# Will this change to a Trainium2 kernel pass its check?

The kernel runs 3 model parts in a row (wavlm, owsm, tinymoe) on the 8 cores of one Trainium2 chip. It is written with Tile and Bass and kept as a source tree under src/, which a build step joins into one file. The check builds it, runs it in the instruction-level simulator with the race detector on, and compares the outputs with a reference. The source before the change passes.

## The change

~~~diff
--- a/src/schedule.py
+++ b/src/schedule.py
@@ -69,9 +69,9 @@
     o_attention.queries_keys(ctx)
     w_handover.send(ctx, 1)
     o_attention.attend(ctx, {
-        0: [o_attention.values], 1: [gate.statistics], 2: [gate.normalise], 3: [gate.turn],
-        4: [lambda w: gate.convolve(w, 0)], 5: [lambda w: gate.product(w, 0), lambda w: gate.convolve(w, 1)],
-        6: [lambda w: gate.product(w, 1)]})
+        0: [gate.statistics, o_attention.values], 1: [gate.normalise, gate.turn],
+        2: [lambda w: gate.convolve(w, 0), lambda w: gate.product(w, 0)],
+        3: [lambda w: gate.convolve(w, 1), lambda w: gate.product(w, 1)]})
     gate.send(ctx, 0)
     gate.send(ctx, 1)
     o_attention.send_head(ctx, 0)
~~~

## Review

The diff moves gate.statistics, gate.normalise, gate.turn, gate.convolve and gate.product to earlier keys of the o_attention.attend dictionary, and puts gate.statistics ahead of o_attention.values at key 0. This look reads src/schedule.py around the hunk. What runs before and after attend, and which memory contexts stand open there?

~~~text
$ cat -n src/schedule.py | sed -n '30,100p'
30	    ctx.exchange.open(["w_mixr"], 1)
31	    w_loads.first(ctx, stream)
32	    w_loads.second(ctx, stream)
33	    o_loads.vectors(ctx, stream)
34	    t_loads.vectors(ctx, stream)
35	    consts.keep_warm(ctx, 7, 12)
36	    project.turn_x(ctx)
37	    consts.keep_warm(ctx, 7, 6)
38	    project.qkv(ctx)
39	    w_attention.attend(ctx, {half: [lambda w, half=half: project.values(w, half)] for half in range(2)})
40	    w_attention.scatter_mix(ctx)
41	    ctx.exchange.close()
42	    ctx.nc.scalar.preload_act_table(ACT.Gelu_apprx_tanh)
43	    z = mixout.begin(ctx)
44	    sent = mixout.widen(ctx)
45	    constants.columns(ctx)
46	    w_loads.third(ctx, stream, sent)
47	    z, chunks = mixout.project(ctx, z)
48	    o_loads.weights(ctx, stream)
49	    consts.keep_warm(ctx, 7, 7)
50	    mixout.first_norm(ctx, z, chunks)
51	    mixout.residual(ctx)
52	    constants.diagonals(ctx)
53	    ffn.second_norm(ctx, 1, ffn.both(ctx, 1, (6, 7), (2, 3)))
54	def owsm(ctx, stream):
55	    ctx.exchange.open(EARLY, 9)
56	    gate.clear_pads(ctx)
57	    constants.own_rows(ctx)
58	    norm_in.normalise_own(ctx)
59	    products = constants.bias_products(ctx)
60	    feed = ffn.up(ctx, 0)
61	    constants.folded_sums(ctx, *products)
62	    constants.folded_gains(ctx)
63	    t_loads.tables(ctx)
64	    norm_in.turn(ctx)
65	    constants.folded_attention_gain(ctx)
66	    t_loads.cache(ctx, stream, "k", ctx.rows_arrived)
67	    local_in.gate(ctx)
68	    local_in.product_half(ctx)
69	    o_attention.queries_keys(ctx)
70	    w_handover.send(ctx, 1)
71	    o_attention.attend(ctx, {
72	        0: [o_attention.values], 1: [gate.statistics], 2: [gate.normalise], 3: [gate.turn],
73	        4: [lambda w: gate.convolve(w, 0)], 5: [lambda w: gate.product(w, 0), lambda w: gate.convolve(w, 1)],
74	        6: [lambda w: gate.product(w, 1)]})
75	    gate.send(ctx, 0)
76	    gate.send(ctx, 1)
77	    o_attention.send_head(ctx, 0)
78	    o_attention.send_head(ctx, 1)
79	    ctx.exchange.close()
80	    output.clear(ctx)
81	    ctx.exchange.open(LATE, 14, "late")
82	    constants.folded_mid_gain(ctx)
83	    branch.local_out(ctx)
84	    merge.convolve(ctx, 1)
85	    consts.keep_warm(ctx, 7, 3)
86	    branch.attention_out(ctx)
87	    merge.convolve(ctx, 0)
88	    merge.project(ctx)
89	    w_handover.store(ctx, 1)
90	    x2 = merge.begin(ctx)
91	    merge.total(ctx, x2)
92	    t_loads.weights(ctx, stream, norm_mid.run(ctx, x2))
93	    rows = ffn.down(feed, (2, 3), (6, 7))
94	    mlp.up(ctx)
95	    turned = norm.begin(ctx)
96	    mlp.down(ctx)
97	    ffn.second_norm(ctx, 0, rows)
98	    w_handover.send(ctx, 0)
99	    cache.turn(ctx, ctx.arena.banks(3, 1), range(0, 8))
100	    return turned
~~~

Lines 69 to 78 of src/schedule.py show o_attention.attend followed by gate.send and o_attention.send_head, with ctx.exchange opened at line 55 and closed at 79. The gate name of the diff points to src/owsm/gate.py if the package name owsm holds. What do statistics, normalise, turn, convolve and product allocate, read and write?

~~~text
$ cat -n src/owsm/gate.py | sed -n '1,80p'
1	from src.common.ctx import ALU, BF16, F32
2	from src.common.exchange import GATHER
3	from src.common.matmul import accumulate, affine, transpose
4	from src.owsm.config import EPS, HALF, PAD, TAPS, TOKENS, TT
5	def clear_pads(ctx):
6	    ctx.nc.gpsimd.memset(ctx.new("o_ut")[:], 0.0)
7	    ctx.nc.gpsimd.memset(ctx.new("o_pair")[:], 0.0)
8	def statistics(work):
9	    ctx, nc, flags, small = work.ctx, work.nc, work.flags, work.ctx["o_stats"]
10	    for t in range(TT):
11	        last = nc.vector.bn_aggr(small[:, 2 * t : 2 * t + 2], ctx["o_gsr"][:, :, 6 * t : 6 * t + 6])
12	    r, var = small[:, 8 : 8 + TT], small[:, 1 : 2 * TT : 2]
13	    shifted = nc.gpsimd.tensor_scalar(r, var, 1.0, EPS, ALU.mult, ALU.add)
14	    flags.hold(shifted, flags.set("aggregated", last))
15	    root = nc.gpsimd.tensor_tensor(r, r, ctx["minus_half"][:, 0:TT], ALU.pow)
16	    flags.set("root", flags.hold(root, flags.set("shifted", shifted)))
17	    flags.finish("aggregated", ctx["o_gsr"])
18	    flags.finish("root", ctx["minus_half"])
19	def normalise(work):
20	    ctx, nc, flags, small = work.ctx, work.nc, work.flags, work.ctx["o_stats"]
21	    gn = ctx.new("o_gn")
22	    for t in range(TT):
23	        out = nc.vector.tensor_scalar(gn[:, t, :], ctx["o_gate"][:, t, :], small[:, 2 * t : 2 * t + 1], small[:, 8 + t : 9 + t], ALU.subtract, ALU.mult)
24	        if t == 0:
25	            flags.hold(out, ("root", 1))
26	    flags.set("normalised", out)
27	    flags.finish("normalised", small, ctx["o_gate"])
28	def turn(work):
29	    ctx, nc, flags = work.ctx, work.nc, work.flags
30	    ut, chan = ctx["o_ut"], ctx["o_chan32"]
31	    flags.wait(nc.tensor, ("normalised", 1))
32	    for i, side in enumerate(("dve", "act")):
33	        ps = work.spare[i][:].bitcast(BF16)[:, 0:TOKENS].rearrange("p (t x) -> p t x", t=TT)
34	        for t in range(TT):
35	            last = transpose(nc, ps[:, t, :], ctx["o_gn"][:, t, i:HALF:2], ctx["ident"][:])
36	        turned = flags.set("gate_in", last)
37	        dst = ut[:, i, PAD : PAD + TOKENS].rearrange("p (t x) -> p t x", t=TT)
38	        out = affine(nc, side, dst, ps, chan[:, 0, i : i + 1], chan[:, 1, i : i + 1])
39	        flags.set(f"{side}_gate", flags.hold(out, turned))
40	        flags.finish(f"{side}_gate", chan, ut)
41	    flags.finish("gate_in", ctx["o_gn"], ctx["ident"])
42	def convolve(work, i):
43	    ctx, nc, flags = work.ctx, work.nc, work.flags
44	    flags.wait(nc.tensor, (("dve_gate", "act_gate")[i], 1))
45	    taps = [(ctx["o_diag"][:, i, j, :], ctx["o_ut"][:, i, j : j + TOKENS]) for j in range(TAPS)]
46	    flags.set("conv", accumulate(nc, work.spare[i][:], taps))
47	    flags.finish("conv", ctx["o_diag"], ctx["o_ut"])
48	def product(work, i):
49	    ctx, nc, flags, ps, au = work.ctx, work.nc, work.flags, work.spare[i], work.ctx.new(f"o_au{i}")
50	    flags.set(f"product{i}", flags.hold(nc.vector.tensor_tensor(au[:], ps[:], ctx["o_at"][:, i, :], ALU.mult), ("conv", i + 1)))
51	    flags.finish(f"product{i}", au, ps, ctx["o_at"])
52	def send(ctx, i):
53	    ctx.exchange.send(ctx["o_aur"][:, i, :, :], ctx[f"o_au{i}"][:], GATHER)
~~~

In src/owsm/gate.py turn and convolve write work.spare[0] and work.spare[1], normalise allocates o_gn, product allocates o_au0 and o_au1, and orders come from named flags. The attend of the diff belongs to o_attention, so src/owsm/attention.py follows. What are the spare banks, what does values write, and how are hooks handed on?

~~~text
$ cat -n src/owsm/attention.py | sed -n '1,75p'
1	from src.common.attend import MIX, Attention
2	from src.common.ctx import ALU, BF16, F32
3	from src.common.exchange import GATHER
4	from src.common.matmul import accumulate, affine, transpose
5	from src.owsm.config import HEAD, HEADS, KT, SCALE, TOKENS, TT
6	from src.owsm.constants import B_K, B_Q, B_V
7	def queries_keys(ctx):
8	    nc, h, w, b = ctx.nc, ctx["o_h"], ctx["o_wqkv"], ctx["o_bcols"]
9	    banks = ctx.arena.banks(1, 2)
10	    qps, kps = (banks.take((128, TOKENS), F32, n) for n in "qk")
11	    for i, ps in enumerate((qps, kps)):
12	        accumulate(nc, ps[:], [(w[:, i, k, :], h[:, k, :]) for k in range(KT)])
13	    nc.vector.tensor_scalar(ctx.new("o_qt")[:], qps[:], b[:, B_Q : B_Q + 1], SCALE, ALU.add, ALU.mult)
14	    affine(nc, "act", ctx.new("o_kt")[:], kps[:], bias=b[:, B_K : B_K + 1])
15	    nc.gpsimd.memset(ctx.new("o_v")[:], 1.0)
16	def values(work):
17	    ctx, nc, flags, h, w, v = work.ctx, work.nc, work.flags, work.ctx["o_h"], work.ctx["o_wqkv"], work.ctx["o_v"]
18	    ps = work.spare[0]
19	    for t in range(TT):
20	        mm = accumulate(nc, ps[:, 128 * t : 128 * (t + 1)], [(h[:, k, 128 * t : 128 * (t + 1)], w[:, 2, k, :]) for k in range(KT)])
21	    out = affine(nc, "act", v[:, :, :, 0:HEAD], ps[:].rearrange("p (t h e) -> p t h e", t=TT, e=HEAD))
22	    flags.set("values", flags.hold(out, flags.set("v_in", mm)))
23	    flags.finish("v_in", h, w)
24	    flags.finish("values", v)
25	def tiles(ctx):
26	    mix, rel, v = ctx.new("o_mix"), ctx["o_rel"], ctx["o_v"]
27	    for h in range(HEADS):
28	        rows = slice(HEAD * h, HEAD * (h + 1))
29	        for j in range(TT):
30	            first = 128 * (TT - 1 - j)
31	            yield dict(q=ctx["o_qt"][rows, 128 * j : 128 * (j + 1)], k=ctx["o_kt"][rows, :], bias=rel[:, h, first : first + TOKENS],
32	                       v=[v[:, r, h, :] for r in range(TT)], out=mix[:, j, rows])
33	def turned_view(bank):
34	    return bank[:].bitcast(BF16)[:, 0:TOKENS].rearrange("p (t x) -> p t x", t=TT)
35	def turn_head(work, h):
36	    ctx, nc, flags, rows = work.ctx, work.nc, work.flags, slice(HEAD * h, HEAD * (h + 1))
37	    mixt = ctx.new(f"o_mixt{h}")
38	    ps = turned_view(work.spare[h])
39	    flags.wait(nc.tensor, (f"product{h}", 1))
40	    for i in (TT * h + TT - 2, TT * h + TT - 1):
41	        flags.wait(nc.tensor, work.written[i])
42	    for j in range(TT):
43	        last = transpose(nc, ps[rows, j, :], ctx["o_mix"][:, j, rows], ctx["ident"][:])
44	    turned = flags.set("head", last)
45	    out = affine(nc, "dve", mixt[rows, :], ps[rows].rearrange("p j t -> p (j t)"), bias=ctx["o_bcols"][rows, B_V : B_V + 1])
46	    flags.set(f"head{h}", flags.hold(out, turned))
47	    flags.finish(f"head{h}", mixt, work.spare[h], ctx["o_bcols"])
48	    flags.finish("head", ctx["o_mix"], ctx["ident"])
49	def send_head(ctx, h):
50	    rows = slice(HEAD * h, HEAD * (h + 1))
51	    ctx.exchange.send(ctx["o_mixr"][rows], ctx[f"o_mixt{h}"][rows, :], GATHER)
52	def attend(ctx, gate_steps):
53	    ctx.new("o_stats")
54	    inputs = [ctx[n] for n in ("o_qt", "o_kt", "o_rel", "o_v")]
55	    work = Attention(ctx, "o", list(tiles(ctx)), inputs, ctx["o_mix"], ((0, 1, 2), (3, 4), (5,)),
56	                     "aggregated shifted root normalised gate_in dve_gate act_gate conv product0 product1 head head0 head1")
57	    work.spare = [ctx.arena.bank(b, (128, TOKENS), F32, "spare") for b in (6, 7)]
58	    between = {step: [*more] for step, more in gate_steps.items()}
59	    for h in range(HEADS):
60	        between.setdefault(TT * (h + 1) - 1 + MIX, []).append(lambda w, h=h: turn_head(w, h))
61	    work.run(between)
~~~

In src/owsm/attention.py values writes bank 6 as work.spare[0] at line 20 and the Act side reads it at line 21, under the flag values; gate.turn writes the same spare[0] after waiting for normalised. Lines 1 and 55 point to src/common/attend.py. Where do hooks stand in each step, and which tensor wait consumes values?

~~~text
$ cat -n src/common/attend.py | sed -n '1,80p'
1	from src.common.ctx import BF16, F32
2	from src.common.matmul import accumulate, affine, transpose
3	from src.common.softmax import exp_rows, minus_max
4	from src.common.sync import Flags
5	TURN, MIX = 2, 3
6	SIDES = ("dve", "act")
7	class Attention:
8	    def __init__(self, ctx, name, tiles, inputs, out, banks, more=""):
9	        arena, self.ctx, self.nc, self.work = ctx.arena, ctx, ctx.nc, tiles
10	        self.keys = tiles[0]["k"].shape[-1]
11	        self.kt = self.keys // 128
12	        s, t, o = banks
13	        self.s = [arena.bank(b, (128, self.keys), F32, "s") for b in s]
14	        self.t = [arena.bank(b, (128, self.kt, 128), BF16, "pt") for b in t]
15	        self.o = [arena.bank(b, (128, 65), F32, "o") for b in o]
16	        self.p = [ctx.new(f"{name}_p{i}") for i in range(3)]
17	        self.pt = [ctx.new(f"{name}_pt{i}") for i in range(3)]
18	        self.soft = ctx.new(f"{name}_soft")
19	        self.flags = Flags(ctx, "scored maximum exp turned dve act mixed inverse dve_out act_out v_in values " + more)
20	        self.inputs, self.out, self.copied, self.written = inputs, out, {}, {}
21	    def col(self, c, i):
22	        at = c * len(self.work) + i
23	        return self.soft[:, at : at + 1]
24	    def scores(self, i):
25	        w, s, flags = self.work[i], self.s[i % len(self.s)], self.flags
26	        scored = flags.set("scored", accumulate(self.nc, s[:], [(self.ctx["flip"][:], w["bias"]), (w["q"], w["k"])]))
27	        flags.set("maximum", flags.hold(minus_max(self.nc, self.col(0, i), s[:]), scored))
28	    def exp(self, i):
29	        flags, p = self.flags, self.p[i % 3]
30	        flags.set("exp", flags.hold(exp_rows(self.nc, p[:], self.s[i % len(self.s)][:], self.col(0, i)), ("maximum", i + 1)))
31	    def turn(self, i):
32	        flags, p, ps, pt = self.flags, self.p[i % 3], self.t[i % 2], self.pt[i % 3]
33	        flags.wait(self.nc.tensor, ("exp", i + 1))
34	        for r in range(self.kt):
35	            last = transpose(self.nc, ps[:, r, :], p[:, 128 * r : 128 * (r + 1)], self.ctx["ident"][:])
36	        side, turned = SIDES[i % 2], flags.set("turned", last)
37	        self.copied[i] = flags.set(side, flags.hold(affine(self.nc, side, pt[:], ps[:]), turned))
38	    def mix(self, i):
39	        flags, w, pt, o = self.flags, self.work[i], self.pt[i % 3], self.o[i % len(self.o)]
40	        if i == 0:
41	            flags.wait(self.nc.tensor, ("values", flags.counts["values"]))
42	        flags.wait(self.nc.tensor, self.copied[i])
43	        if i >= len(self.o):
44	            flags.wait(self.nc.tensor, self.written[i - len(self.o)])
45	        mixed = flags.set("mixed", accumulate(self.nc, o[:], [(pt[:, r, :], w["v"][r]) for r in range(self.kt)]))
46	        inverse = flags.set("inverse", flags.hold(self.nc.vector.reciprocal(self.col(1, i), o[:, 64:65]), mixed))
47	        side = SIDES[1 - i % 2]
48	        out = affine(self.nc, side, w["out"], o[:, 0:64], scale=self.col(1, i))
49	        self.written[i] = flags.set(f"{side}_out", flags.hold(out, inverse))
50	    def run(self, between=None):
51	        n, flags, done = len(self.work), self.flags, {}
52	        with self.ctx.tc.tile_critical(name="attend", done=done):
53	            for i in range(n + MIX):
54	                if i < n:
55	                    self.scores(i)
56	                if 0 <= i - TURN < n:
57	                    self.turn(i - TURN)
58	                if 0 <= i - MIX < n:
59	                    self.mix(i - MIX)
60	                if i < n:
61	                    self.exp(i)
62	                for more in (between or {}).get(i, ()):
63	                    more(self)
64	            flags.finish("scored", self.ctx["flip"], *self.inputs)
65	            flags.finish("exp", *self.s)
66	            flags.finish("turned", *self.p)
67	            flags.finish("mixed", self.ctx["ident"], *self.pt, *self.inputs)
68	            for side in SIDES:
69	                flags.finish(side, *self.t)
70	                flags.finish(f"{side}_out", self.out, self.soft, *self.o)
71	            flags.done(done)
~~~

src/common/attend.py lines 53 to 63 run scores, turn, mix, exp and then the hooks, and line 41 puts the values wait in mix(0) at step 3, so the gate.turn hook at step 1 now comes before it. Line 4 points to src.common.sync. What do hold, wait, set and finish of Flags really emit?

~~~text
$ grep -rnE . src/common/sync.py
1:class Flags:
2:    def __init__(self, ctx, names):
3:        names, pool = names.split(), ctx.semaphores
4:        pool += [ctx.tc.alloc_semaphore(f"flag{i}") for i in range(len(pool), len(names))]
5:        self.sems = dict(zip(names, pool))
6:        self.counts = dict.fromkeys(self.sems, 0)
7:        self.tiles = {n: [] for n in self.sems}
8:    def set(self, name, instruction):
9:        instruction.then_inc(self.sems[name], 1)
10:        self.counts[name] += 1
11:        return name, self.counts[name]
12:    def wait(self, engine, event):
13:        name, value = event
14:        engine.wait_ge(self.sems[name], value)
15:    def hold(self, instruction, event):
16:        name, value = event
17:        instruction.wait_op(self.sems[name], value, "sem-ge")
18:        return instruction
19:    def finish(self, name, *tiles):
20:        self.tiles[name] += [t[:] for t in tiles]
21:    def done(self, into):
22:        for name, sem in self.sems.items():
23:            if self.counts[name]:
24:                into[(sem, self.counts[name])] = self.tiles[name]
~~~

The steps of src/common/attend.py leave open the count of steps and the memory of the tiles that normalise and product allocate in src/owsm/gate.py. This look searches src for o_gn, o_au, o_wqkv, o_stats, o_mixt and the sizes of src/owsm/config.py. Where do these tiles lie, and what are HEADS, TT and TOKENS?

~~~text
$ grep -rnE 'o_gn|o_au|"o_wqkv|"o_stats|o_mixt|^(HEADS|TT|TOKENS|HEAD|KT|HALF|TAPS|PAD)\b|^[A-Z, ]+ = .*(TOKENS|HEADS)' src
src/tinymoe/config.py:4:KT = KT_A + KT_B
src/wavlm/config.py:1:TOKENS, DIM, HIDDEN = 1024, 768, 3072
src/wavlm/config.py:3:SLICE = HEADS * HEAD
src/wavlm/config.py:4:KT = DIM // 128
src/wavlm/config.py:5:TT = BLOCK // 128
src/wavlm/config.py:13:HALF = 64
src/schedule.py:24:EARLY, LATE = "w_all1 o_nr o_gsr o_mixr o_aur".split(), "o_mgr o_n2r o_x2r o_first o_mdr w_all0 o_all t_partr".split()
src/owsm/config.py:2:TOKENS, DIM, WIDE = 384, 1024, 2048
src/owsm/config.py:3:HEADS, HEAD = 2, 64
src/owsm/config.py:5:KT = DIM // 128
src/owsm/config.py:6:TT = TOKENS // 128
src/owsm/config.py:10:HALF = 256
src/owsm/config.py:11:TAPS, PAD = 9, 4
src/owsm/constants.py:36:    nc, win, wqkv, mup = ctx.nc, ctx["o_win"], ctx["o_wqkv"], ctx["o_wmup"]
src/owsm/constants.py:58:    scale_rows(ctx.nc, "dve", ctx["o_wqkv"][:].rearrange("p i k n -> p k i n"), gain(ctx, "g_a")[1])
src/owsm/gate.py:9:    ctx, nc, flags, small = work.ctx, work.nc, work.flags, work.ctx["o_stats"]
src/owsm/gate.py:20:    ctx, nc, flags, small = work.ctx, work.nc, work.flags, work.ctx["o_stats"]
src/owsm/gate.py:21:    gn = ctx.new("o_gn")
src/owsm/gate.py:35:            last = transpose(nc, ps[:, t, :], ctx["o_gn"][:, t, i:HALF:2], ctx["ident"][:])
src/owsm/gate.py:41:    flags.finish("gate_in", ctx["o_gn"], ctx["ident"])
src/owsm/gate.py:49:    ctx, nc, flags, ps, au = work.ctx, work.nc, work.flags, work.spare[i], work.ctx.new(f"o_au{i}")
src/owsm/gate.py:53:    ctx.exchange.send(ctx["o_aur"][:, i, :, :], ctx[f"o_au{i}"][:], GATHER)
src/owsm/plan.py:8:        Buf("o_wqkv", (128, 3, KT, 128), BF16, load, "o_attn"),
src/owsm/plan.py:46:        Buf("o_stats", (128, 16), F32, "o_attn", "o_attn"),
src/owsm/plan.py:49:        *(Buf(f"o_mixt{h}", (128, TOKENS), BF16, "o_attn", "o_branch") for h in range(HEADS)),
src/owsm/plan.py:51:        Buf("o_gn", (128, TT, HALF), BF16, "o_attn", "o_attn"),
src/owsm/plan.py:53:        *(Buf(f"o_au{i}", (128, TOKENS), BF16, "o_attn", "o_branch") for i in range(2)),
src/owsm/plan.py:54:        Buf("o_aur", (128, 2, 8, TOKENS), BF16, "w_hand", "o_branch"),
src/owsm/attention.py:8:    nc, h, w, b = ctx.nc, ctx["o_h"], ctx["o_wqkv"], ctx["o_bcols"]
src/owsm/attention.py:17:    ctx, nc, flags, h, w, v = work.ctx, work.nc, work.flags, work.ctx["o_h"], work.ctx["o_wqkv"], work.ctx["o_v"]
src/owsm/attention.py:37:    mixt = ctx.new(f"o_mixt{h}")
src/owsm/attention.py:51:    ctx.exchange.send(ctx["o_mixr"][rows], ctx[f"o_mixt{h}"][rows, :], GATHER)
src/owsm/attention.py:53:    ctx.new("o_stats")
src/owsm/loads.py:32:        stream.load("o_wqkv", by_partition(ins[f"owsm_w_{k}"]), lambda t, i=i: t[:, i, :, :])
src/owsm/branch.py:11:    accumulate(ctx.nc, ps[:], [(ctx["o_wout"][:, r, i, :], ctx["o_aur"][:, i, r, :]) for i in range(2) for r in range(8)])
~~~

src/common/sync.py shows Flags emitting only the named increments and waits, with finish merely listing tiles for the end; the search gives TT 3 and HEADS 2, so six work items, and lets o_gn and the o_au tiles begin in phase o_attn. Line 3 of gate.py and line 4 of attention.py point to src/common/matmul.py, and line 3 of src/common/attend.py to src/common/softmax.py, for the engines. Which engines do affine, transpose and accumulate use?

~~~text
$ grep -rnE 'def |nc\.|return|if ' src/common/matmul.py
2:def accumulate(nc, out, pairs, start=True, stop=True):
5:        done = nc.tensor.matmul(out, lhsT, rhs, start=start and i == 0, stop=stop and i == last)
6:    return done
7:def transpose(nc, out, in_, ident):
8:    return nc.tensor.transpose(out, in_, ident)
9:def affine(nc, engine, out, in_, scale=None, bias=None):
10:    tensor = nc.gpsimd if engine == "pool" else nc.vector
11:    if engine == "act":
12:        if scale is None and bias is None:
13:            return nc.scalar.copy(out, in_)
14:        return nc.scalar.activation(out, in_, ACT.Identity, bias=0.0 if bias is None else bias, scale=1.0 if scale is None else scale)
15:    if scale is None and bias is None:
16:        return tensor.tensor_copy(out, in_)
17:    if bias is None:
18:        return tensor.tensor_scalar(out, in_, scale, None, ALU.mult)
19:    if scale is None:
20:        return tensor.tensor_scalar(out, in_, bias, None, ALU.add)
21:    return tensor.tensor_scalar(out, in_, scale, bias, ALU.mult, ALU.add)
~~~

The Flags lines left no hidden order, so an order between the ACT read in values and the tensor write in gate.turn could still come through the maximum, exp or root chain. src/common/attend.py line 3 imports exp_rows and minus_max from src.common.softmax. On which engine does minus_max run, and can it carry an order from the ACT engine at step 1?

~~~text
$ cat -n src/common/softmax.py | sed -n '1,40p'
1	from src.common.ctx import ACT, ALU, AXIS
2	def minus_max(nc, out, scores):
3	    return nc.vector.tensor_reduce(out, scores, AXIS.X, ALU.max, negate=True)
4	def exp_rows(nc, out, scores, neg_max, row_sum=None):
5	    return nc.scalar.activation(out, scores, ACT.Exp, bias=neg_max, scale=1.0, accum_out=row_sum)
~~~

The grep named src/owsm/plan.py lines 46, 51 and 53 for o_stats, o_gn and the o_au tiles; the allocations of o_gn and the o_au tiles move earlier within attend. This look reads the plan for neighbours with phases that end or begin around o_attn. Which tiles of the critical section share phases with o_gn or o_au?

~~~text
$ cat -n src/owsm/plan.py | sed -n '1,70p'
1	from src.common.arena import Buf
2	from src.common.ctx import BF16, F32
3	from src.owsm.config import DIM, HALF, HEAD, HEADS, KT, MERGE_TAPS, OWN, PAD, TAPS, TOKENS, TT
4	def bufs():
5	    load = "w_out"
6	    return [
7	        Buf("o_win", (128, KT, 2 * HALF), BF16, load, "o_local"),
8	        Buf("o_wqkv", (128, 3, KT, 128), BF16, load, "o_attn"),
9	        Buf("o_wo", (128, 8, 128), BF16, load, "o_branch"),
10	        Buf("o_wout", (128, 8, 2, 128), BF16, load, "o_branch"),
11	        Buf("o_wmerge", (128, 2, DIM), BF16, load, "o_merge"),
12	        Buf("o_wmup", (128, KT, 256), BF16, load, "o_mup"),
13	        Buf("o_wmdown", (128, 2, DIM), BF16, load, "o_mdown"),
14	        Buf("o_rel", (128, HEADS, 640), BF16, load, "o_attn"),
15	        Buf("o_rows", (16, 128), BF16, "w_load", "w_hand"),
16	        Buf("o_cols", (128, 16), F32, "w_load", "o_mup"),
17	        Buf("o_gains", (128, 6, KT), BF16, "w_load", "o_mid"),
18	        Buf("o_gains32", (128, 6, KT), F32, "w_out", "o_mid"),
19	        Buf("o_bin", (128, 2), BF16, "w_load", "w_hand"),
20	        Buf("o_chan", (128, 2, 2), BF16, "w_load", "w_up"),
21	        Buf("o_chan32", (128, 2, 2), F32, "w_out", "o_attn"),
22	        Buf("o_bcols", (128, 7), F32, "w_hand", "o_mup"),
23	        Buf("o_brow", (1, 2, HALF), BF16, "w_hand", "o_local"),
24	        Buf("o_taps", (TAPS, HALF), BF16, "w_load", "w_up"),
25	        Buf("o_mtaps", (2 * MERGE_TAPS, 128), BF16, "w_load", "w_up"),
26	        Buf("o_tapcols", (128, 2 * TAPS + 2 * MERGE_TAPS), F32, "w_out", "w_up"),
27	        Buf("o_diag", (128, 2, TAPS, 128), BF16, "w_up", "o_attn"),
28	        Buf("o_mdiag", (128, 2, MERGE_TAPS, 128), BF16, "w_up", "o_merge"),
29	        Buf("o_bgate", (1, HALF), BF16, "w_load", "w_hand"),
30	        Buf("o_bmerge", (1, DIM), BF16, "w_load", "o_merge"),
31	        Buf("o_bmdown", (1, DIM), BF16, "w_load", "t_out"),
32	        Buf("o_own", (64, OWN), BF16, "w_hand", "o_merge"),
33	        Buf("o_small", (128, 128), F32, "w_hand", "o_mid"),
34	        Buf("o_n", (64, DIM), BF16, "w_hand", "w_hand"),
35	        Buf("o_nr", (128, TT, DIM), BF16, "w_hand", "o_local"),
36	        Buf("o_h", (128, KT, TOKENS), BF16, "o_local", "o_attn"),
37	        Buf("o_at", (128, 2, TOKENS), BF16, "o_local", "o_attn"),
38	        Buf("o_gate", (128, TT, HALF), F32, "o_local", "o_attn"),
39	        Buf("o_gs", (128, 6 * TT), F32, "o_local", "o_qkv"),
40	        Buf("o_gsr", (128, 8, 6 * TT), F32, "w_hand", "o_attn"),
41	        Buf("o_qt", (128, TOKENS), BF16, "o_qkv", "o_attn"),
42	        Buf("o_kt", (128, TOKENS), BF16, "o_qkv", "o_attn"),
43	        Buf("o_v", (128, TT, HEADS, HEAD + 1), BF16, "o_qkv", "o_attn"),
44	        *(Buf(f"o_p{i}", (128, TOKENS), BF16, "o_attn", "o_attn") for i in range(3)),
45	        *(Buf(f"o_pt{i}", (128, TT, 128), BF16, "o_attn", "o_attn") for i in range(3)),
46	        Buf("o_stats", (128, 16), F32, "o_attn", "o_attn"),
47	        Buf("o_soft", (128, 32), F32, "o_attn", "o_attn"),
48	        Buf("o_mix", (128, TT, 128), BF16, "o_attn", "o_attn"),
49	        *(Buf(f"o_mixt{h}", (128, TOKENS), BF16, "o_attn", "o_branch") for h in range(HEADS)),
50	        Buf("o_mixr", (128, 8, TOKENS), BF16, "w_hand", "o_branch"),
51	        Buf("o_gn", (128, TT, HALF), BF16, "o_attn", "o_attn"),
52	        Buf("o_ut", (128, 2, TOKENS + 2 * PAD), BF16, "w_hand", "o_attn"),
53	        *(Buf(f"o_au{i}", (128, TOKENS), BF16, "o_attn", "o_branch") for i in range(2)),
54	        Buf("o_aur", (128, 2, 8, TOKENS), BF16, "w_hand", "o_branch"),
55	        Buf("o_pair", (128, 2, TOKENS + 2), BF16, "w_hand", "o_merge"),
56	        Buf("o_put", (128, 2, TOKENS), BF16, "o_merge", "o_merge"),
57	        *(Buf(f"o_mg{j}", (128, DIM), BF16, "o_merge", "o_mid") for j in range(TT)),
58	        Buf("o_mgr", (128, TT, DIM), BF16, "o_branch", "o_mid"),
59	        Buf("o_x2", (OWN, DIM), F32, "o_mid", "t_out"),
60	        Buf("o_x2s", (OWN, 2, DIM), BF16, "o_mid", "o_mup"),
61	        Buf("o_n2", (OWN, DIM), BF16, "o_mid", "o_mup"),
62	        Buf("o_n2r", (128, TT, DIM), BF16, "o_branch", "o_mup"),
63	        Buf("o_x2r", (128, 2, DIM), BF16, "o_branch", "t_out"),
64	        Buf("o_h2", (128, KT, TOKENS), BF16, "o_mup", "o_mup"),
65	        Buf("o_hid", (128, 2, TOKENS), BF16, "o_mup", "o_mdown"),
66	        *(Buf(f"o_md{j}", (128, DIM), BF16, "o_mdown", "t_out") for j in range(TT)),
67	        Buf("o_mdr", (128, TT, DIM), BF16, "o_branch", "t_out"),
68	        Buf("o_first", (128, DIM), BF16, "o_branch", "t_out"),
69	        Buf("o_y1", (OWN, DIM), BF16, "t_norm", "t_out"),
70	    ]
~~~

The notes so far leave open how the critical section of src/common/attend.py line 52 is ordered against earlier and later work, and whether Tile inserts waits inside it. This look searches lib/concourse for tile_critical. Which lines define it?

~~~text
$ grep -rnE 'tile_critical|in_critical|critical_section' lib/concourse
(library or docs, not printed)
~~~

In src/common/matmul.py affine with act runs on nc.scalar, and softmax puts minus_max on nc.vector and exp_rows on nc.scalar; the plan gives phases, not addresses, so sharing of bytes stays open there. The last grep pointed to lib/concourse/tile_rust.pyi line 849 as the definition. Does the section add waits between accesses inside its body?

~~~text
$ cat -n lib/concourse/tile_rust.pyi | sed -n '845,924p'
(library or docs, not printed)
~~~

The phases in src/owsm/plan.py give o_gn and the o_au tiles a life that begins in o_attn, beside o_h, o_wqkv and o_p, but no address. Line 1 there imports Buf from src.common.arena. How does the arena place buffers?

~~~text
$ grep -rnE 'def |first|last|phase|overlap|release|tile\(|offset|bank' src/common/arena.py
11:    first: str
12:    last: str
14:    def bytes(self):
19:def pack(bufs, stages):
21:    placed, offsets = [], {}
22:    order = sorted(bufs, key=lambda b: (-(at[b.last] - at[b.first] + 1) * b.bytes, b.name))
24:        lo, hi = at[b.first], at[b.last]
33:        offsets[b.name] = off
36:    return offsets
38:    def __init__(self, arena, ids):
40:    def take(self, shape, dtype, name):
41:        bank = self.ids[self.k % len(self.ids)]
43:        return self.arena.bank(bank, shape, dtype, name)
45:    def __init__(self, tc, bufs, stages):
48:        self.offsets = pack(bufs, stages)
51:        self.psum = tc.psum_pool(name="banks", bufs=1)
52:    def __enter__(self):
56:    def __exit__(self, *exc):
59:    def tile(self, name):
61:        return self.sb_pool.tile(list(b.shape), b.dtype, name=name, offset=self.offsets[name])
62:    def bank(self, bank, shape, dtype, name):
64:        return self.ps_pool.tile(list(shape), dtype, name=f"{name}_{self.count}", offset=bank * BANK_BYTES)
65:    def banks(self, *ids):
~~~

src/common/arena.py line 24 takes the first and last stage of each buffer and line 33 sets an offset at pack time; the lines shown do not include the overlap test. The lines read of the Tile stub give the signature of tile_critical and state no rule on waits inside its body, so that question stays unanswered. How does the check end on the unguarded bank 6 handoff?

## Verdict

1. The change puts gate.turn at step 1 and convolve(0) at step 2. src/owsm/attention.py line 57 makes work.spare[0] bank 6; values fills it at step 0 (line 20) and the ACT engine copies it out (line 21).
2. Before: gate.turn came at step 3. src/common/attend.py runs mix(0) at step 3 ahead of the hooks, and its line 41 made the tensor engine wait for values, after the copy.
3. Now: gate.turn's tensor transposes into spare[0] follow scores(1), with gate.py line 31 waiting for normalised alone. That flag comes from nc.vector, whose chain is maximum, aggregated, shifted and root, on vector, gpsimd and tensor. The copy on nc.scalar is in none of these. turn(0), the first tensor wait for exp, comes at step 2. This hazard should fire: an overwrite of bank 6 unordered with its read.
4. Waits in a cycle: normalise needs root, root needs shifted, shifted needs aggregated, all queued earlier; convolve needs dve_gate and act_gate, queued at step 1. None closes a cycle.
5. Counts: sync.py lines 8 to 18 number each flag; conv keeps its order 0, 1. turn_head(0), step 5, and turn_head(1), step 8, still wait for product0 and product1.
6. Memory: offsets come from pack; the overlap test was not read, so sharing of o_gn or o_au stays open, likely harmless. Waits added by Tile inside the section stay open too, likely absent. Step 3 weighs most.

Forecast: data race.

## The check

~~~text
tile_stack_wavlm_owsm_tinymoe.py: 47 modules, 1712 lines
E   concourse.bass_interp.WorkerRaceCondition: Worker process crashed during simulation: 3 (exit code 1), 4 (exit code 1), 5 (exit code 1), 6 (exit code 1), 8 (exit code 1)
E   Worker 3 raised bass_rust.PsumBankConflict: PSUM bank conflict (core 2): PE WRITE(spare_68_2194) and the earlier Activation READ(spare_68_2194) both use PSUM bank 6, partitions 0-31, and nothing orders them: the earlier instruction is Activation instruction #58 and engine PE is only synchronized with Activation instructions through #56. Two engines may not access one 2048-byte PSUM bank within the same 32-partition quadrant at the same time, reads included and whether or not their bytes overlap (here partitions 0-127 on Activation and 0-127 on PE): the bank is one single-ported RAM per partition and the hardware does not arbitrate. On trn2 the NEFF runs to completion and NRT reports TRAINIUM_NC_ERROR_TYPE_PSUM_COLLISION (NRT_EXEC_COMPLETED_WITH_ERR, code 1004), a colliding read can return corrupted data and a colliding Activation or DVE write is mostly dropped; measured for every pairing of a PE write, an Activation read or write and a DVE read or write in one block, clean across quadrants and across banks. Order the two with a semaphore wait, or put them on different banks. (neu
E   Prior Instruction I-2231 : ACT TensorCopy wait:S[flag10]>=3 out=[dt.bfloat16@o_v_1600_set:[[390, 128], [65, 6], [1, 64]]] in=[dt.float32@spare_68_2194_set:[[384, 128], [1, 384]]]  update:S[flag11]++1 layer=timed_kernel
E   Current Instruction I-2241 :  PE Matmult wait:S[DMAHOSTGEN2_88]>=32 out=[dt.bfloat16@spare_68_2194_set:[[768, 128], [1, 128]]] in=[dt.bfloat16@ident_109_set:[[128, 128], [1, 128]], dt.bfloat16@o_gn_2236_set:[[768, 128], [2, 128]]] start_tensor_calc=True stop_tensor_calc=True is_transpose=True tile_size=(128, 128) tile_position=(0, 0)  layer=timed_kernel
E   Prior READ AP: PhysicalAccessPattern(ap=[[384, 128], [1, 384]], offset=0, dtype=dt.float32, dynamic_ap_info=None, memref='spare_68_2194', memsetref='spare_68_2194_set', shape_register=None, bass_ap=None)
E   Current WRITE AP: PhysicalAccessPattern(ap=[[768, 128], [1, 128]], offset=0, dtype=dt.bfloat16, dynamic_ap_info=None, memref='spare_68_2194', memsetref='spare_68_2194_set', shape_register=None, bass_ap=None)
E   Prior Instruction Traceback:
E     File "test_sim_stack_wavlm_owsm_tinymoe.py", line 1161, in test_tile_stack_wavlm_owsm_tinymoe
E       _rtest()
E     File "test_sim_stack_wavlm_owsm_tinymoe.py", line 867, in test_tile_stack_wavlm_owsm_tinymoe
E       _ret = tile_stack_wavlm_owsm_tinymoe_kernel(tc, ins, outs)
E     File "src/main.py:16, in tile_stack_wavlm_owsm_tinymoe_kernel
E       schedule__run(ctx)
E     File "src/schedule.py:126, in schedule__run
E       schedule__tinymoe(ctx, stream, schedule__owsm(ctx, stream))
E     File "src/schedule.py:71, in schedule__owsm
E       owsm_attention__attend(ctx, {
E     File "src/owsm/attention.py:61, in owsm_attention__attend
E       work.run(between)
E     File "src/common/attend.py:63, in run
E       more(self)
E     File "src/owsm/attention.py:21, in owsm_attention__values
E       out = common_matmul__affine(nc, "act", v[:, :, :, 0:owsm_config__HEAD], ps[:].rearrange("p (t h e) -> p t h e", t=owsm_config__TT, e=owsm_config__HEAD))
E     File "src/common/matmul.py:13, in common_matmul__affine
E       return nc.scalar.copy(out, in_)
E   Current Instruction Traceback:
E     File "test_sim_stack_wavlm_owsm_tinymoe.py", line 1161, in test_tile_stack_wavlm_owsm_tinymoe
E       _rtest()
E     File "test_sim_stack_wavlm_owsm_tinymoe.py", line 867, in test_tile_stack_wavlm_owsm_tinymoe
E       _ret = tile_stack_wavlm_owsm_tinymoe_kernel(tc, ins, outs)
E     File "src/main.py:16, in tile_stack_wavlm_owsm_tinymoe_kernel
E       schedule__run(ctx)
E     File "src/schedule.py:126, in schedule__run
E       schedule__tinymoe(ctx, stream, schedule__owsm(ctx, stream))
E     File "src/schedule.py:71, in schedule__owsm
E       owsm_attention__attend(ctx, {
E     File "src/owsm/attention.py:61, in owsm_attention__attend
E       work.run(between)
E     File "src/common/attend.py:63, in run
E       more(self)
...
E       last = common_matmul__transpose(nc, ps[:, t, :], ctx["o_gn"][:, t, i:owsm_config__HALF:2], ctx["ident"][:])
E     File "src/common/matmul.py:8, in common_matmul__transpose
E       return nc.tensor.transpose(out, in_, ident)
E   (The other workers' errors are in this exception's `raised`, and on stderr.)
1 failed
~~~

## Finding the cause

The check reports a PSUM bank conflict on bank 6: PE Matmult I-2241 of gate.turn against ACT TensorCopy I-2231 of values. Before patching, the other early step deserves a look: gate.statistics at step 0 reads o_gsr. Where is o_gsr produced and received in src, and does its sending stand before attend?

~~~text
$ grep -rnE 'o_gsr|work\.spare|"values"|"o_gate"' src
src/wavlm/project.py:45:        flags.wait(nc.tensor, ("values", 2))
src/wavlm/project.py:53:        flags.set("values", flags.hold(out, made))
src/wavlm/project.py:55:    flags.finish("values", v, work.v_bank, ctx["w_bv"])
src/schedule.py:24:EARLY, LATE = "w_all1 o_nr o_gsr o_mixr o_aur".split(), "o_mgr o_n2r o_x2r o_first o_mdr w_all0 o_all t_partr".split()
src/common/attend.py:41:            flags.wait(self.nc.tensor, ("values", flags.counts["values"]))
src/owsm/local_in.py:15:    out, gs = ctx.new("o_gate"), ctx.new("o_gs")
src/owsm/local_in.py:19:    ctx.exchange.send(ctx["o_gsr"][:], gs[:], GATHER)
src/owsm/gate.py:11:        last = nc.vector.bn_aggr(small[:, 2 * t : 2 * t + 2], ctx["o_gsr"][:, :, 6 * t : 6 * t + 6])
src/owsm/gate.py:17:    flags.finish("aggregated", ctx["o_gsr"])
src/owsm/gate.py:23:        out = nc.vector.tensor_scalar(gn[:, t, :], ctx["o_gate"][:, t, :], small[:, 2 * t : 2 * t + 1], small[:, 8 + t : 9 + t], ALU.subtract, ALU.mult)
src/owsm/gate.py:27:    flags.finish("normalised", small, ctx["o_gate"])
src/owsm/gate.py:33:        ps = work.spare[i][:].bitcast(BF16)[:, 0:TOKENS].rearrange("p (t x) -> p t x", t=TT)
src/owsm/gate.py:46:    flags.set("conv", accumulate(nc, work.spare[i][:], taps))
src/owsm/gate.py:49:    ctx, nc, flags, ps, au = work.ctx, work.nc, work.flags, work.spare[i], work.ctx.new(f"o_au{i}")
src/owsm/plan.py:38:        Buf("o_gate", (128, TT, HALF), F32, "o_local", "o_attn"),
src/owsm/plan.py:40:        Buf("o_gsr", (128, 8, 6 * TT), F32, "w_hand", "o_attn"),
src/owsm/attention.py:18:    ps = work.spare[0]
src/owsm/attention.py:22:    flags.set("values", flags.hold(out, flags.set("v_in", mm)))
src/owsm/attention.py:24:    flags.finish("values", v)
src/owsm/attention.py:38:    ps = turned_view(work.spare[h])
src/owsm/attention.py:47:    flags.finish(f"head{h}", mixt, work.spare[h], ctx["o_bcols"])
src/owsm/attention.py:57:    work.spare = [ctx.arena.bank(b, (128, TOKENS), F32, "spare") for b in (6, 7)]
~~~

The printed message names one conflicting pair in worker 3, and the list of crashed workers may hide others. This look searches check.log for the errors of each worker. Do all of them name the same pair of spare accesses, or is a second pair of instructions at fault?

~~~text
$ grep -rnE 'raised |PsumBankConflict|Race|Prior Instruction I|Current Instruction I' check.log
350:E   concourse.bass_interp.WorkerRaceCondition: Worker process crashed during simulation: 3 (exit code 1), 4 (exit code 1), 5 (exit code 1), 6 (exit code 1), 8 (exit code 1)
351:E   Worker 3 raised bass_rust.PsumBankConflict: PSUM bank conflict (core 2): PE WRITE(spare_68_2194) and the earlier Activation READ(spare_68_2194) both use PSUM bank 6, partitions 0-31, and nothing orders them: the earlier instruction is Activation instruction #58 and engine PE is only synchronized with Activation
353:E   Prior Instruction I-2231 : ACT TensorCopy wait:S[flag10]>=3 out=[dt.bfloat16@o_v_1600_set:[[390, 128], [65, 6], [1, 64]]] in=[dt.float32@spare_68_2194_set:[[384, 128], [1, 384]]]  update:S[flag11]++1 layer=timed_kernel
354:E   Current Instruction I-2241 :  PE Matmult wait:S[DMAHOSTGEN2_88]>=32 out=[dt.bfloat16@spare_68_2194_set:[[768, 128], [1, 128]]] in=[dt.bfloat16@ident_109_set:[[128, 128], [1, 128]], dt.bfloat16@o_gn_2236_set:[[768, 128], [2, 128]]] start_tensor_calc=True stop_tensor_calc=True is_transpose=True tile_size=(128, 12
~~~

The log prints the error of worker 3 alone, which names the pair I-2231 and I-2241, and src/owsm/local_in.py line 19 sends o_gs into o_gsr, with local_in.gate called at line 67 of src/schedule.py, before attend. Line 41 of src/common/attend.py already uses a tensor wait on values. Does the same wait ahead of gate.turn cure the conflict with the new steps kept?

The message names PE WRITE by Matmult I-2241 and the earlier Activation READ by TensorCopy I-2231, both on bank 6. The read is the copy of work.spare[0] into o_v at src/owsm/attention.py line 21; the write is the first transpose of gate.turn, src/owsm/gate.py line 35. The change's line 1: [gate.normalise, gate.turn] moved gate.turn from step 3 to step 1. At step 3 it followed mix(0), where src/common/attend.py line 41 waits for values on the tensor engine. At step 1 the only flag that gate.turn makes the tensor engine wait for is normalised, a vector flag whose chain through root, shifted, aggregated and maximum holds no increment of the copy. The values flag is set by that copy at line 22, count 1, so waiting for it orders the pair.

~~~diff
--- a/src/owsm/gate.py
+++ b/src/owsm/gate.py
@@ -29,6 +29,7 @@
     ctx, nc, flags = work.ctx, work.nc, work.flags
     ut, chan = ctx["o_ut"], ctx["o_chan32"]
     flags.wait(nc.tensor, ("normalised", 1))
+    flags.wait(nc.tensor, ("values", 1))
     for i, side in enumerate(("dve", "act")):
         ps = work.spare[i][:].bitcast(BF16)[:, 0:TOKENS].rearrange("p (t x) -> p t x", t=TT)
         for t in range(TT):
~~~

The check likely passes: the tensor engine waits at step 1 for the ACT copy, which needs the values matmuls of step 0, so no cycle arises. The later uses of banks 6 and 7 keep their waits on dve_gate, act_gate, conv and product.

~~~text
tile_stack_wavlm_owsm_tinymoe.py: 47 modules, 1713 lines
Relative error of output 0 in the simulator: 3.132e-03
Relative error of output 1 in the simulator: 5.435e-03
Relative error of output 2 in the simulator: 6.024e-03
1 passed
~~~

## Why

In src/owsm/attention.py, values fills work.spare[0], PSUM bank 6, and the ACT engine copies it into o_v, incrementing the flag values. gate.turn in src/owsm/gate.py transposes into that same bank. The change moved gate.turn from step 3 to step 1, ahead of mix(0), where src/common/attend.py line 41 makes the tensor engine wait for values. The wait for normalised did not order the write after the copy, and the check raised PsumBankConflict between TensorCopy I-2231 and Matmult I-2241. A tensor wait for values, count 1, in gate.turn was the one edit, and the run then passed with the moved steps kept. In these runs, gate.turn's overwrite of bank 6 failed when it preceded the tensor engine's wait for values, and held in both passing versions, where it followed such a wait.

Read before the verdict: src/schedule.py:30-100, src/owsm/gate.py:1-80, src/owsm/attention.py:1-75, src/common/attend.py:1-80, src/common/softmax.py:1-40, src/owsm/plan.py:1-70, lib/concourse/tile_rust.pyi:845-924.
